# Will this change to a Trainium2 kernel pass its check?

The kernel runs 3 model parts in a row (pythia, phi, minicpm) on the 8 cores of one Trainium2 chip. It is written with Tile and Bass and kept as a source tree under src/, which a build step joins into one file. The check builds it, runs it in the instruction-level simulator with the race detector on, and compares the outputs with a reference. The source before the change passes.

## The change

~~~diff
--- a/src/main.py
+++ b/src/main.py
@@ -22,7 +22,7 @@
     "phi.sum1 minicpm.att0",
     "minicpm.att1 phi.end1 phi.store0",
     "minicpm.att2",
-    "minicpm.values phi.store1 minicpm.mix minicpm.x2",
+    "minicpm.values minicpm.mix minicpm.x2 phi.store1",
     "minicpm.ffn minicpm.output phi.closed",
 )
 def input_shard_spec():
--- a/src/minicpm/attention.py
+++ b/src/minicpm/attention.py
@@ -79,8 +79,8 @@
         out = k.ctxt[:, n, 2 * pair : 2 * pair + 2, :]
         k.mul("v", out, context_bank(k, pair)[:, n], k.rsb[pair][:])
 def att0(k):
+    receive_queries(k, k.wait("queries", k.qe[:].rearrange("p n i m -> p (n i m)")))
     new_latent(k)
-    receive_queries(k, k.wait("queries", k.qe[:].rearrange("p n i m -> p (n i m)")))
     rope_scores(k, 0)
     new_latent_norm(k)
     rot_evacuations(k, 1, "aa")
@@ -101,19 +101,19 @@
         maximum(k, 1, g)
     negated_max(k, 1)
 def att2(k):
-    for groups in ((0, 1), (2, 3)):
+    for groups, engines in (((0, 1), "aa"), ((2, 3), "vv")):
         weight_transposes(k, 0, groups)
-        weight_evacuations(k, 0, groups, "vv")
+        weight_evacuations(k, 0, groups, engines)
+        for s in range(2):
+            context(k, 0, s, groups)
     softmax_sums(k, 0)
     for g in range(4):
         pair_exponentials(k, 1, g)
     new_exponential(k, 1)
-    for groups in ((0, 1), (2, 3)):
-        for s in range(2):
-            context(k, 0, s, groups)
     new_context(k, 0)
     spread_reciprocals(k, 0)
     weight_transposes(k, 1, (0, 1))
+    k.wait("weights")
     weight_evacuations(k, 1, (0, 1), "vv")
     normalize_context(k, 0)
     context(k, 1, 0, (0, 1))
--- a/src/minicpm/cache.py
+++ b/src/minicpm/cache.py
@@ -56,7 +56,7 @@
 def new_latent_norm(k):
     for pair in range(2):
         k.dve.tensor_reduce(k.ssq[:, pair : pair + 1], _new_rows(k, pair)[:, C + ROT :], AX.X, ALU.add)
-    inverse_rms(k, k.rst[:], k.ssq[:], C, EPS)
+    inverse_rms(k, k.rst[:], k.ssq[:], C, EPS, by_exp=True)
     for pair in range(2):
         latent, factor = _new_rows(k, pair)[:, 0:C], k.rst[:, pair : pair + 1]
         k.dve.scalar_tensor_tensor(k.nlat[:, pair, 0:C], latent, factor, k.gcb[:], ALU.mult, ALU.mult)
--- a/src/minicpm/config.py
+++ b/src/minicpm/config.py
@@ -29,7 +29,7 @@
 ROW_SIN = ROW_COS + 32
 ROW_END = ROW_SIN + 32
 WARM = {
-    "queries": 2, "before the mix": 8, "mix": 6,
+    "queries": 3, "weights": 1, "before the mix": 8, "mix": 6,
     "x2": 9, "activation": 4, "hid": 1, "shares": 6,
 }
 SHARDS = shards(
--- a/src/minicpm/loads.py
+++ b/src/minicpm/loads.py
@@ -44,7 +44,7 @@
 def down_ends(k):
     rest = load(k.wdr, (k.wdr[:], k.ins["w_down"][KT_F * P :, :]))
     tiles = k.ins["w_down"][0 : KT_F * P, :].rearrange("(p t) n -> p t n", p=P)
-    return [rest, *one_each(k.wdl, lambda n: tiles[:, KT_F - 1, D // 2 * n : D // 2 * n + D // 2])]
+    return [*w_down(k, [0]), rest, *one_each(k.wdl, lambda n: tiles[:, KT_F - 1, D // 2 * n : D // 2 * n + D // 2])]
 def down_late(k):
-    return w_down(k, range(len(DOWN)))
+    return w_down(k, range(1, len(DOWN)))
 
--- a/src/minicpm/plan.py
+++ b/src/minicpm/plan.py
@@ -94,7 +94,7 @@
 BANKS = {
     "whole": (0, 1, 2, 3, 4, 5, 6, 7),
     "wait": {
-        "queries": 0, "before the mix": 5,
+        "queries": 0, "weights": 0, "before the mix": 5,
         "mix": 2, "x2": 0, "activation": 2,
         "hid": 2, "shares": 0,
     },
~~~

## Review

The change touches attention order, warm-up banks, the norm's inverse root and weight loads. Which banks does each of the score, weight, context and reciprocal steps in src/minicpm/attention.py name?

~~~text
$ cat -n src/minicpm/attention.py | sed -n '1,80p'
1	from src.common.base import ALU, CORES, F32, P
2	from src.common.order import free_of
3	from src.common.pe import GROUPS, turn
4	from src.common.softmax import exponentials, negated_max_of, row_max, total_and_inverse
5	from src.minicpm.cache import (
6	    new_context, new_exponential, new_latent, new_latent_columns, new_latent_norm, new_scores, rot_evacuations,
7	)
8	from src.minicpm.config import B, C, H, HL, ROW, SCALE
9	def receive_queries(k, warm):
10	    regions = [k.whole16("received", n)[:, 0 : HL * B] for n in range(3)]
11	    rope, *lat = [region.rearrange("p (h r i) -> p h r i", h=HL, r=CORES) for region in regions]
12	    flat = lambda out: out.rearrange("p r i -> p (r i)")
13	    pairs = [
14	        (flat(rope[rows, h]), k.qrecv[:, ROW * h + C : ROW * h + ROW]) for rows in GROUPS for h in range(HL)
15	    ]
16	    pairs += [
17	        (flat(lat[n][:, h]), k.qrecv[:, ROW * h + P * n : ROW * h + P * n + P]) for n in range(2) for h in range(HL)
18	    ]
19	    turn(k, pairs, k.ident[0:B, 0:B])
20	    for letter, dst, src in (("a", k.qr[:], rope), ("v", k.qe[:, 0], lat[0]), ("a", k.qe[:, 1], lat[1])):
21	        dst = dst[:, :, 0:H].rearrange("p i (h r) -> p i h r", r=CORES)
22	        inst = k.copy(letter, dst, src.rearrange("p h r i -> p i h r"))
23	        free_of(k.tc, inst, warm, "PE runs it ahead of the transposes copied here")
24	def scores_bank(k, pair, g):
25	    return k.whole("scores", [pair, g])
26	def rope_scores(k, pair):
27	    for s in range(2):
28	        i = 2 * pair + s
29	        for g in ((1, 2, 3, 0), (0, 1, 2, 3))[pair]:
30	            rows = GROUPS[g]
31	            keys = k.rott[rows, 4 * i : 4 * i + 4, :].rearrange("p n s -> p (n s)")
32	            k.mm(scores_bank(k, pair, g)[64 * s : 64 * s + 64, :], k.qr[rows, i, :], keys, start=True)
33	def scores(k, pair, g):
34	    for n in range(2):
35	        for s in range(2):
36	            i = 2 * pair + s
37	            k.mm(scores_bank(k, pair, g)[64 * s : 64 * s + 64, :], k.qe[:, n, i, :], k.kt[i][:, g::4, :, n])
38	def maximum(k, pair, g):
39	    row_max(k, k.mx[pair][:, g : g + 1], scores_bank(k, pair, g))
40	def negated_max(k, pair):
41	    negated_max_of(k, k.nb[pair][:], k.mx[pair][:], k.snew[:, pair : pair + 1], SCALE, k.m4[pair][:])
42	def pair_exponentials(k, pair, g):
43	    src = scores_bank(k, pair, g).rearrange("q (b u p) -> q b p u", b=2, u=2)
44	    exponentials(k, k.pm[:, 2 * g : 2 * g + 2], src, k.nb[pair][:], SCALE, sums=k.sums[pair][:, g : g + 1])
45	def softmax_sums(k, pair):
46	    k.dve.tensor_scalar(k.dg[pair][:], k.idp[:], k.sums[pair][:, 4:5], None, ALU.mult)
47	    total_and_inverse(k, k.total[pair][:], k.rs[pair][:], k.sums[pair][:])
48	def weight_bank(k, pair, groups, s):
49	    return k.whole("weights", [(pair, groups[0]), s])
50	def weight_transposes(k, pair, groups):
51	    for g in groups:
52	        for b in (2 * g, 2 * g + 1):
53	            for s in range(2):
54	                rows, col = slice(64 * s, 64 * s + H), H * (b - 2 * groups[0])
55	                words = k.pm[rows, b].rearrange("q p u -> q (p u)").bitcast(F32)
56	                k.tr(weight_bank(k, pair, groups, s)[:, col : col + H], words, k.identf[rows, rows])
57	def weight_evacuations(k, pair, groups, engines):
58	    first, n = 2 * groups[0], 2 * len(groups)
59	    for s in range(2):
60	        dst = k.ptw[pair][:, s, first : first + n].rearrange("p b m u -> p (b m u)").bitcast(F32)
61	        k.copy(engines[s], dst, weight_bank(k, pair, groups, s)[:, 0 : n * H])
62	def context_bank(k, pair):
63	    return k.whole("context", pair)[:, 0 : 4 * H].rearrange("c (k s m) -> c k s m", k=2, s=2)
64	def context(k, pair, s, groups):
65	    ptw, i, out = k.ptw[pair], 2 * pair + s, context_bank(k, pair)
66	    for g in groups:
67	        for b in (2 * g, 2 * g + 1):
68	            for u in range(2):
69	                t = 4 * (2 * (b % 2) + u) + g
70	                for n in range(2):
71	                    start = (s, b, u, n) == (0, 0, 0, 0)
72	                    k.mm(out[:, n, s, :], k.lat[i][:, t, n::2], ptw[:, s, b, :, u], start=start)
73	def spread_reciprocals(k, pair):
74	    out = k.whole("reciprocals", pair)[:, 0:P]
75	    k.tr(out, k.rs[pair][:].to_broadcast([P, P]), k.identf[:])
76	    k.copy("v", k.rsb[pair][:], out.rearrange("c (s m) -> c s m", s=2)[:, :, 0:H])
77	def normalize_context(k, pair):
78	    for n in range(2):
79	        out = k.ctxt[:, n, 2 * pair : 2 * pair + 2, :]
80	        k.mul("v", out, context_bank(k, pair)[:, n], k.rsb[pair][:])
~~~

The change touches BANKS in src/minicpm/plan.py, which was not yet shown. Which banks do weights, context, scores, reciprocals and the wait tiles take?

~~~text
$ cat -n src/minicpm/plan.py | sed -n '80,127p'
80	    "mixt": held([P, 5, 4, B], "mix"),
81	    "part": held([P, NL], "mix ffn"),
82	    "x2s": held([B, KD, B], "mix ffn"),
83	    "h2t": held([P, KD, B], "ffn"),
84	    "sq2": held([P, KD, B], "ffn"),
85	    "sqs": held([P, B], "ffn"),
86	    "r2": held([P, 1], "ffn", F32),
87	    "gz": held([P, 224], "values ffn", F32),
88	    "hid": held([P, 224], "ffn"),
89	    "hidt": held([P, KT_F, B], "ffn"),
90	    "hidr": held([REM, B], "ffn"),
91	    "psend": held([P, CORES, NB], "ffn"),
92	    "fin": held([P, NB], "ffn"),
93	}
94	BANKS = {
95	    "whole": (0, 1, 2, 3, 4, 5, 6, 7),
96	    "wait": {
97	        "queries": 0, "before the mix": 5,
98	        "mix": 2, "x2": 0, "activation": 2,
99	        "hid": 2, "shares": 0,
100	    },
101	    "rows": 0,
102	    "w_uk": (4, 5),
103	    "x": (4, 5),
104	    "rms": 7,
105	    "new": 3,
106	    "queries": 0,
107	    "absorbed": (6, 1),
108	    "rope": 2,
109	    "keys": (0, 5),
110	    "staging": (((4, 3), (6, 1)), ((7, 2), (4, 3)), ((6, 1), (7, 2)), ((4, 3), (6, 1))),
111	    "position": (7, 4),
112	    "columns": 7,
113	    "received": (2, 6, 0),
114	    "scores": ((0, 1, 2, 3), (4, 5, 6, 7)),
115	    "weights": {(0, 0): (0, 1), (0, 2): (2, 3), (1, 0): (1, 3), (1, 2): (4, 5), (1, 3): (1, 3)},
116	    "context": (0, 2),
117	    "reciprocals": (2, 6),
118	    "heads": (0, 1, 2),
119	    "mix": (7, 0, 1, 3, 4),
120	    "w_o": (2, 6),
121	    "x2": (3, 4),
122	    "gate_up": 5,
123	    "squares": 7,
124	    "hid": (0, 1, 3, 4),
125	    "down": (2, 7, 0),
126	    "out": 6,
127	}
~~~

Lines 94 to 127 of src/minicpm/plan.py put context pair 0 in bank 0, weights (0, 0) in banks 0 and 1, and received in banks 2, 6 and 0, while the change puts the new wait tile in bank 0. One hazard is a wait tile over the live context. Where in src/ are wait, WARM, warm and free_of defined and used?

~~~text
$ grep -rnE '\bwait\(|WARM|warm|free_of|"wait"' src
src/pythia/config.py:26:WARM = {"statistics": 100, "second gains": 16}
src/pythia/layer.py:12:    TILES, BANKS, SHARDS, WARM = plan.TILES, plan.BANKS, config.SHARDS, config.WARM
src/pythia/plan.py:51:    "warm": 3,
src/pythia/passes.py:21:    wait = k.scratch("warm", (T - P) // 4)
src/common/layer.py:28:        return [self.mm(out, zeros(self, P), moving, start=True) for _ in range(self.WARM[wait])]
src/common/order.py:5:def free_of(tc, inst, others, reason):
src/common/exchange.py:4:from src.common.order import free_of
src/common/exchange.py:57:        return free_of(self.tc, inst, self.triggers, "the arrivals cover the data")
src/phi/config.py:30:WARM = {}
src/phi/layer.py:73:    TILES, BANKS, SHARDS, WARM = plan.TILES, plan.BANKS, config.SHARDS, config.WARM
src/minicpm/mix.py:59:    k.wait("before the mix")
src/minicpm/mix.py:61:    k.wait("mix")
src/minicpm/mix.py:69:    waiting = k.wait("x2")
src/minicpm/config.py:31:WARM = {
src/minicpm/layer.py:27:    TILES, BANKS, SHARDS, WARM = plan.TILES, plan.BANKS, config.SHARDS, config.WARM
src/minicpm/layer.py:58:    def wait(self, name, moving=None):
src/minicpm/layer.py:59:        return self.idle(self.whole("wait", name), name, moving)
src/minicpm/plan.py:96:    "wait": {
src/minicpm/attention.py:2:from src.common.order import free_of
src/minicpm/attention.py:9:def receive_queries(k, warm):
src/minicpm/attention.py:23:        free_of(k.tc, inst, warm, "PE runs it ahead of the transposes copied here")
src/minicpm/attention.py:83:    receive_queries(k, k.wait("queries", k.qe[:].rearrange("p n i m -> p (n i m)")))
src/minicpm/ffn.py:91:    k.wait("activation")
src/minicpm/ffn.py:93:    k.wait("hid")
src/minicpm/ffn.py:96:    k.wait("shares")
~~~

The grep shows src/minicpm/layer.py lines 58 and 59 sending each wait through whole("wait", name), and src/common/layer.py line 28 gives each idle matmul start=True on zeros. Does whole() cache a tile or allocate a new one at every use?

~~~text
$ cat -n src/minicpm/layer.py | sed -n '1,59p'
1	from src.common.base import BANK, BF16, CORES, D, KD, P
2	from src.common.layer import Layer
3	from src.common.stream import SHORT
4	from src.minicpm import config, plan
5	from src.minicpm.attention import att0, att1, att2
6	from src.minicpm.config import B, GATED
7	from src.minicpm.constants import double_angles
8	from src.minicpm.ffn import ffn, output
9	from src.minicpm.front import (
10	    begin, keys, project, ready, rms_of_x, second_cache, squares_of_x, x_arrived,
11	)
12	from src.minicpm.loads import early_cache, first_cache, gate_up, small, w_q
13	from src.minicpm.mix import await_x2, mix, values
14	def hand(k):
15	    k.stream.run("minicpm_queries", [*w_q(k), *small(k)], row=SHORT)
16	    double_angles(k)
17	def early(k):
18	    k.stream.run("minicpm_early_cache", early_cache(k), row=SHORT)
19	def fetch(k):
20	    k.stream.run("minicpm_first_cache", first_cache(k), row=SHORT)
21	def gate(k):
22	    before_x, to = GATED
23	    k.stream.run("minicpm_gate0", gate_up(k, range(1, before_x)))
24	    k.stream.run("minicpm_gate1", gate_up(k, range(before_x, to)), k.x_there)
25	class MiniCPM(Layer):
26	    NAME = "minicpm"
27	    TILES, BANKS, SHARDS, WARM = plan.TILES, plan.BANKS, config.SHARDS, config.WARM
28	    FLOWS = config.FLOWS
29	    STAGES = {"meet": lambda k: None, "early": early, "fetch": fetch, "hand": hand, "more": second_cache, "gate": gate}
30	    STAGES |= {"ready": ready, "arrived": x_arrived, "start": begin}
31	    STAGES |= {"squares": squares_of_x, "rms": rms_of_x, "project": project, "keys": keys}
32	    STAGES |= {"att0": att0, "att1": att1, "att2": att2, "values": values, "mix": mix, "x2": await_x2, "ffn": ffn}
33	    STAGES |= {"output": output}
34	    def start(self):
35	        self.banks = [self.bank("whole", [P, BANK], at=n) for n in range(8)]
36	        self.banks16 = [b[:].bitcast(BF16) for b in self.banks]
37	    def arrivals(self):
38	        return self.kvrecv, self.qrecv, self.inbox
39	    @property
40	    def x(self):
41	        return self.inbox[0:B, 0:D]
42	    @property
43	    def mrecv(self):
44	        return self.inbox[:, 0:640]
45	    @property
46	    def x2t(self):
47	        return self.inbox[:, 640 : 640 + KD * B].rearrange("p (t b) -> p t b", b=B)
48	    @property
49	    def precv(self):
50	        return self.inbox[:, D:].rearrange("p (s n) -> p s n", s=CORES)
51	    @property
52	    def orow(self):
53	        return self.x
54	    def whole(self, purpose, at=None):
55	        return self.banks[self.bank_number(purpose, at)][:]
56	    def whole16(self, purpose, at=None):
57	        return self.banks16[self.bank_number(purpose, at)]
58	    def wait(self, name, moving=None):
59	        return self.idle(self.whole("wait", name), name, moving)
~~~

src/minicpm/layer.py lines 34 to 35 and 54 to 59 show one static tile per bank. The attention file was cut at line 80, where the changed functions begin. What do att0, att1 and att2 run, in order?

~~~text
$ cat -n src/minicpm/attention.py | sed -n '81,132p'
81	def att0(k):
82	    new_latent(k)
83	    receive_queries(k, k.wait("queries", k.qe[:].rearrange("p n i m -> p (n i m)")))
84	    rope_scores(k, 0)
85	    new_latent_norm(k)
86	    rot_evacuations(k, 1, "aa")
87	    for g in range(4):
88	        scores(k, 0, g)
89	        maximum(k, 0, g)
90	        if g == 1:
91	            new_latent_columns(k)
92	    new_scores(k)
93	    negated_max(k, 0)
94	def att1(k):
95	    for g in range(4):
96	        pair_exponentials(k, 0, g)
97	    new_exponential(k, 0)
98	    rope_scores(k, 1)
99	    for g in range(4):
100	        scores(k, 1, g)
101	        maximum(k, 1, g)
102	    negated_max(k, 1)
103	def att2(k):
104	    for groups in ((0, 1), (2, 3)):
105	        weight_transposes(k, 0, groups)
106	        weight_evacuations(k, 0, groups, "vv")
107	    softmax_sums(k, 0)
108	    for g in range(4):
109	        pair_exponentials(k, 1, g)
110	    new_exponential(k, 1)
111	    for groups in ((0, 1), (2, 3)):
112	        for s in range(2):
113	            context(k, 0, s, groups)
114	    new_context(k, 0)
115	    spread_reciprocals(k, 0)
116	    weight_transposes(k, 1, (0, 1))
117	    weight_evacuations(k, 1, (0, 1), "vv")
118	    normalize_context(k, 0)
119	    context(k, 1, 0, (0, 1))
120	    weight_transposes(k, 1, (2,))
121	    weight_evacuations(k, 1, (2,), "va")
122	    context(k, 1, 1, (0, 1))
123	    weight_transposes(k, 1, (3,))
124	    weight_evacuations(k, 1, (3,), "va")
125	    softmax_sums(k, 1)
126	    context(k, 1, 0, (2,))
127	    context(k, 1, 1, (2,))
128	    spread_reciprocals(k, 1)
129	    context(k, 1, 0, (3,))
130	    context(k, 1, 1, (3,))
131	    new_context(k, 1)
132	    normalize_context(k, 1)
~~~

So the new wait in att2 writes bank 0 between context pair 0 and normalize_context, with nothing to relocate it. In src/minicpm/cache.py, which banks and tiles do new_latent, new_latent_norm and new_context read and write?

~~~text
$ cat -n src/minicpm/cache.py | sed -n '12,89p'
12	    dst = k.rott[:, 8 * pair : 8 * pair + 8, :].rearrange("p (i n) (s u) -> p u i n s", i=2, u=2)
13	    return [k.copy(engines[u], dst[:, u], src[:, u]) for u in range(2)][-1]
14	def _half(half):
15	    return [4 * n + 2 * half + j for n in range(4) for j in range(2)]
16	def lat_transposes(k, i, half):
17	    for n, t in enumerate(_half(half)):
18	        words = k.lat[i][:, t, :].bitcast(F32)
19	        for g in range(2):
20	            rows, out = slice(64 * g, 64 * g + 64), k.whole("staging", [i, half, g])
21	            last = k.tr(out[:, 64 * n : 64 * n + 64], words[rows, :], k.identf[rows, rows])
22	    return last
23	def lat_evacuation(k, i, half, g, letter):
24	    words = k.kt[i][:].rearrange("w t p k -> w t (p k)").bitcast(F32)
25	    dst = words.rearrange("w (n h j) p -> w h n j p", h=2, j=2)[:, half]
26	    src = k.whole("staging", [i, half, g]).rearrange("w (n j s) -> w n j s", j=2, s=64)
27	    return k.copy(letter, dst[:, :, :, 64 * g : 64 * g + 64], src)
28	def early_latents(k, sequences):
29	    halves = [(i, half) for i in sequences for half in range(2)]
30	    def step(i, half):
31	        fill = lambda: lat_transposes(k, i, half)
32	        drain = lambda g, letter: lat_evacuation(k, i, half, g, letter)
33	        banks = [k.banks[n] for n in k.bank_number("staging", [i, half])] if (i, half) in halves[-3:] else []
34	        return fill, drain, banks + ([k.kt[i]] if half else [])
35	    whole = [*(k.lat[i] for i in sequences), k.identf]
36	    pipeline.run_halves(k, "early_latents", [step(*half) for half in halves], 3, whole)
37	def new_latent_rows(k):
38	    raw, rope, spread = k.kvrecv, KV - ROT, [B, CORES, KV]
39	    out, squares = k.dexp[:, 0 : CORES * KV].rearrange("q (r j) -> q r j", r=CORES), k.dexp[:, CORES * KV :]
40	    k.mul("p", k.nrow[:], raw[:], k.cm[:])
41	    k.mul("p", k.nturn[:, 0:16], raw[:, rope + 16 : KV], k.sm[:, 0:16])
42	    k.mul("p", k.nturn[:, 16:32], raw[:, rope : rope + 16], k.sm[:, 16:32])
43	    k.add("p", k.nrow[:, rope:], k.nrow[:, rope:], k.nturn[:])
44	    ranks = k.ranks[:].unsqueeze(2).to_broadcast(spread)
45	    k.mul("p", out, k.nrow[:].unsqueeze(1).to_broadcast(spread), ranks)
46	    k.mul("p", k.nsq[:], raw[:], k.lm[:])
47	    k.mul("p", k.nsq[:], k.nsq[:], raw[:])
48	    k.copy("p", squares[:, 0:KV], k.nsq[:])
49	    k.pool.tensor_tensor(out=squares[:, KV:], in0=k.nsq[:], in1=squares[:, 0:KV], op=ALU.subtract)
50	def _new_rows(k, pair):
51	    return k.whole("position", pair)[:, 0 : C + ROT + 2 * KV]
52	def new_latent(k):
53	    for pair in range(2):
54	        sel = k.sel[:, 2 * pair : 2 * pair + 2, :].rearrange("q s m -> q (s m)")
55	        k.mm(_new_rows(k, pair), sel, k.dexp[:], start=True)
56	def new_latent_norm(k):
57	    for pair in range(2):
58	        k.dve.tensor_reduce(k.ssq[:, pair : pair + 1], _new_rows(k, pair)[:, C + ROT :], AX.X, ALU.add)
59	    inverse_rms(k, k.rst[:], k.ssq[:], C, EPS)
60	    for pair in range(2):
61	        latent, factor = _new_rows(k, pair)[:, 0:C], k.rst[:, pair : pair + 1]
62	        k.dve.scalar_tensor_tensor(k.nlat[:, pair, 0:C], latent, factor, k.gcb[:], ALU.mult, ALU.mult)
63	        k.copy("a", k.nlat[:, pair, C:], _new_rows(k, pair)[:, C : C + ROT])
64	def new_latent_columns(k):
65	    columns = k.whole("columns")[:, 384:396]
66	    for pair in range(2):
67	        for n, cols in enumerate((slice(0, C, 2), slice(1, C, 2), slice(C + ROT - P, C + ROT))):
68	            out = columns[:, 6 * pair + 2 * n : 6 * pair + 2 * n + 2]
69	            k.mm(out, k.nlat[:, pair, cols], k.ident[:, 0:P:64], start=pair == 0 and n == 0)
70	    k.copy("a", k.ncol[:].rearrange("p a b -> p (a b)"), columns)
71	def new_scores(k):
72	    out = k.whole("columns")
73	    for s in range(2):
74	        rows = slice(64 * s, 64 * s + 64)
75	        for pair in range(2):
76	            for n in range(2):
77	                col = k.ncol[:, pair, 2 * n + s : 2 * n + s + 1]
78	                k.mm(out[rows, pair : pair + 1], k.qe[:, n, 2 * pair + s, :], col, start=pair == 0 and n == 0)
79	    for s in range(2):
80	        rows = slice(64 * s, 64 * s + 64)
81	        for pair in range(2):
82	            k.mm(out[rows, pair : pair + 1], k.qr[96:P, 2 * pair + s, :], k.ncol[96:P, pair, 4 + s : 5 + s])
83	    k.copy("a", k.snew[:], out[:, 0:2])
84	def new_exponential(k, pair):
85	    exponentials(k, k.sums[pair][:, 4:5], k.snew[:, pair : pair + 1], k.nb[pair][:], SCALE)
86	def new_context(k, pair):
87	    for n in range(2):
88	        out = k.whole("context", pair)[:, 2 * H * n : 2 * H * n + 2 * H]
89	        k.mm(out, k.nlat[:, pair, n:C:2], k.dg[pair][:].rearrange("p s m -> p (s m)"))
~~~

src/minicpm/mix.py holds the minicpm stages of the timeline line in which the change moves phi.store1. What do values, mix and x2 send, wait for and queue?

~~~text
$ cat -n src/minicpm/mix.py | sed -n '1,70p'
1	from src.common.base import CORES, F32, P
2	from src.common.exchange import all_gather
3	from src.common.pe import GROUPS
4	from src.minicpm.config import B, HE, HL, NL
5	from src.minicpm.loads import down_ends, down_late
6	from src.minicpm.ffn import clear_gate_slots, load_silu_table, residual
7	def apply_w_uv(k):
8	    ctx = k.ctxt[:].rearrange("p c i m -> p c (i m)")
9	    parts = [(0, range(HL)), (1, range(3)), (2, range(3, HL))]
10	    for bank, heads in parts:
11	        for c in range(2):
12	            for h in heads:
13	                for j in range(4):
14	                    r = 2 * j + min(bank, 1)
15	                    m, col = CORES * h + r, HE * (h - heads[0])
16	                    out = k.whole("heads", bank)[32 * j : 32 * j + 25, col : col + HE]
17	                    k.mm(out, ctx[:, c, m : m + 121 : 5], k.wuv[:, c, HL * r + h, :], start=h == heads[0] and c == 0)
18	    k.copy("a", k.mixrow[:, 0:NL], k.whole("heads", 0)[:, 0:NL])
19	    k.copy("a", k.mixrow[:, NL + 3 * HE :], k.whole("heads", 2)[:, 0 : 2 * HE])
20	    k.copy("v", k.mixrow[:, NL : NL + 3 * HE], k.whole("heads", 1)[:, 0 : 3 * HE])
21	def send_mix(k):
22	    all_gather(k, k.mrecv[:], [(k.mrecv[:], k.mixrow[0::8, :])], "R p f -> S (R p) f")
23	def transpose_mix(k):
24	    dst = k.mixt[:].bitcast(F32).rearrange("p c j (r i) -> p c j r i", r=CORES)
25	    for c in range(5):
26	        k.tr(k.whole16("mix", c)[:, 0:P], k.mrecv[:, c::5])
27	        src = k.whole("mix", c)[:, 0:64].rearrange("p (r j i) -> p j r i", r=CORES, j=4)
28	        k.copy("av"[c % 2], dst[:, c], src)
29	def _half(half):
30	    return slice(NL // 2 * half, NL // 2 * half + NL // 2)
31	def open_w_o(k):
32	    for half in range(2):
33	        k.mm(k.whole("w_o", half)[0:B, 0 : NL // 2], k.ident[0:B, 0:B], k.xs[:, _half(half)], start=True)
34	def apply_w_o(k):
35	    for c in range(5):
36	        for half in range(2):
37	            for j, rows in enumerate(GROUPS):
38	                out = k.whole("w_o", half)[rows, 0 : NL // 2]
39	                k.mm(out, k.mixt[:, c, j, :], k.wo[:, j, c, _half(half)], start=c == 0 and j > 0)
40	    for half, letter in enumerate("va"):
41	        k.copy(letter, k.part[:, _half(half)], k.whole("w_o", half)[:, 0 : NL // 2])
42	def transpose_x2(k):
43	    out = [k.whole("x2", h)[64 * h : 64 * h + B, 0 : 10 * B].rearrange("p (t b) -> p t b", b=B) for h in range(2)]
44	    for n in range(10):
45	        for h in range(2):
46	            t = 2 * n + h
47	            cols = k.part[:, t::10] if t < 10 else k.part[:, t : t + 10 * (B - 1) + 1 - 10 : 10]
48	            k.mm(out[h][0 : cols.shape[1], n, :], cols, k.s4[:], start=n == 0)
49	    k.copy("v", k.x2s[0:31, 0:10], out[0][0:31])
50	    return k.copy("a", k.x2s[0:31, 10:20], out[1][0:31])
51	def send_x2(k):
52	    flat = lambda ap: ap.rearrange("p t b -> p (t b)")
53	    all_gather(k, flat(k.x2t[:]), [(flat(k.x2t[:]), flat(k.x2s[0::2]))], "R p f -> S (R p) f")
54	def values(k):
55	    apply_w_uv(k)
56	    send_mix(k)
57	    k.stream.run("minicpm_down_ends", down_ends(k), load_silu_table(k))
58	def mix(k):
59	    k.wait("before the mix")
60	    clear_gate_slots(k)
61	    k.wait("mix")
62	    open_w_o(k)
63	    transpose_mix(k)
64	    apply_w_o(k)
65	    transpose_x2(k)
66	    send_x2(k)
67	def await_x2(k):
68	    residual(k)
69	    waiting = k.wait("x2")
70	    k.stream.run("minicpm_down_late", down_late(k), waiting[len(waiting) // 3])
~~~

The wait tile is written with start=True over the whole bank. What do the docs say of the start flag in a matmul?

~~~text
$ grep -rnE 'start(=True| flag|_flag|\b.*(accumul|overwrit|pending|zero))' docs
(library or docs, not printed)
~~~

## Verdict

1. The change adds k.wait("weights") in att2 after spread_reciprocals(k, 0), in bank 0. src/minicpm/layer.py lines 35, 55 and 59 give one fixed tile per bank; src/common/layer.py line 28 multiplies zeros with start=True.
2. BANKS puts context pair 0 in bank 0. Before, nothing wrote that bank between new_context(k, 0) and normalize_context(k, 0). Now zeros replace the context there. Tile likely orders the write after the sums and before the read in normalize_context, so there is no race: ctxt of pair 0 becomes zero and reaches the heads through apply_w_uv.
3. Earlier contexts: weights (0, 2) use banks 2 and 3, the context matmuls keep their order and single start, so this is closed.
4. receive_queries first: received uses 2, 6, 0, position 7, 4; disjoint. The warm matmuls still precede the transposes.
5. Weightiest: step 2, a lost context. The tolerance was not seen, but the loss is likely beyond it.

Forecast: wrong values.

## The check

~~~text
tile_stack_pythia_phi_minicpm_b.py: 48 modules, 2701 lines
Relative error of output 0 in the simulator: 4.075e-03
Relative error of output 1 in the simulator: 5.973e-03
Relative error of output 2 in the simulator: 1.088e-01
E   AssertionError: relative error 1.088059e-01 > 2e-2 in output 2
E   assert 0.10880594449825479 < 0.02
1 failed
~~~

## Finding the cause

The check reported a relative error of 1.088e-01 in output 2 against a limit of 2e-2, so values were wrong, consistent with a lost context, which the message itself does not name. Bank 4 held scores (1, 0), last read in pair_exponentials(k, 1, 0), and next takes weights (1, 2). Does moving the wait to bank 4 bring output 2 within the limit?

The message names output 2, relative error 1.088e-01 above 2e-2; outputs 0 and 1 show no failure. The change's plan.py entry "weights": 0 sends the new k.wait("weights") in att2 to bank 0. Context pair 0 lies in the same fixed bank, finished by new_context(k, 0), and is read later by normalize_context(k, 0). Between them the idle matmul of src/common/layer.py line 28, zeros with start=True over the full bank, replaces the context with zeros, so ctxt of pair 0 is zero and the mix of those sequences is wrong. Bank 4 is free there: scores (1, 0) were read by the exponentials of group 0, whose pm the preceding weight_transposes(k, 1, (0, 1)) needs, and weights (1, 2) overwrite it afterwards on PE.

~~~diff
--- a/src/minicpm/plan.py
+++ b/src/minicpm/plan.py
@@ -94,7 +94,7 @@
 BANKS = {
     "whole": (0, 1, 2, 3, 4, 5, 6, 7),
     "wait": {
-        "queries": 0, "weights": 0, "before the mix": 5,
+        "queries": 0, "weights": 4, "before the mix": 5,
         "mix": 2, "x2": 0, "activation": 2,
         "hid": 2, "shares": 0,
     },
~~~

The kernel likely builds and runs without a race, and output 2 likely falls below the limit of 2e-2, since the context of pair 0 now survives until normalize_context. The other parts of the change stay, including the idle matmul before the weight evacuation.

~~~text
tile_stack_pythia_phi_minicpm_b.py: 48 modules, 2701 lines
Relative error of output 0 in the simulator: 4.075e-03
Relative error of output 1 in the simulator: 5.973e-03
Relative error of output 2 in the simulator: 7.516e-03
1 passed
~~~

## Why

In src/minicpm/plan.py the change gave the new wait "weights" bank 0, which also holds context pair 0. In src/minicpm/layer.py, whole() reaches the one fixed tile of a bank, so both names mean the same memory. In att2 the wait's idle matmul, zeros with start=True, followed new_context(k, 0) and preceded normalize_context(k, 0), which therefore read zeros in place of the context. The changed kernel failed with relative error 1.088e-01 in output 2, above 2e-2; with only this entry set to bank 4, it passed at 7.516e-03. These runs isolate the bank entry; they do not print the zeroed context. The pattern: with nothing written to bank 0 between new_context(k, 0) and normalize_context(k, 0) the kernel passed, and with the idle matmul there it failed.

Read before the verdict: src/minicpm/attention.py:1-80, src/minicpm/plan.py:80-127, src/minicpm/layer.py:1-59, src/minicpm/attention.py:81-132, src/minicpm/cache.py:12-89, src/minicpm/mix.py:1-70.
